# Will this change to a Trainium2 kernel pass its check?

The kernel runs 3 model parts in a row (switch, bloom560, glmedge) on the 8 cores of one Trainium2 chip. It is written with Tile and Bass and kept as a source tree under src/, which a build step joins into one file. The check builds it, runs it in the instruction-level simulator with the race detector on, and compares the outputs with a reference. The source before the change passes.

## The change

~~~diff
--- a/src/bloom560/outproj.py
+++ b/src/bloom560/outproj.py
@@ -21,7 +21,7 @@
     return ticks
 def norm(k, ticks):
     nc, a, pe, v, s, dve, act = k.nc, k.a, k.pe, k.nc.vector, k.nc.scalar, k.dve, k.act
-    warm(k, 3, 12)
+    warm(k, 3, 8)
     for i, (lo, hi) in enumerate(HALVES):
         pe.wait(v, ticks[i])
         last = v.bn_stats(out=a.st2[:, i, :], in_=a.ps[:, lo:hi])
@@ -37,16 +37,16 @@
     dve.wait(nc.tensor, first)
     act.wait(nc.tensor, second)
     ready = {}
-    for odd, bank, eng in ((0, 2, v), (1, 7, s)):
-        zt = a.bank(bank, dtype=BF)
-        for t in range(odd, KT, 2):
-            last = nc.tensor.transpose(zt[:, 64 * (t - odd) : 64 * (t - odd) + 128], a.z3[:, t::KT], a.ident[:])
+    for tiles, bank, eng in (((1, 4, 7), 7, s), ((0, 2, 3, 5, 6), 2, v)):
+        zt = a.bank(bank, dtype=BF).rearrange("p (i t) -> p i t", t=128)
+        for i, t in enumerate(tiles):
+            last = nc.tensor.transpose(zt[:, i, :], a.z3[:, t::KT], a.ident[:])
         pe.wait(eng, pe(last))
-        for t in range(odd, KT, 2):
-            tile, out, g, b = zt[:, 64 * (t - odd) : 64 * (t - odd) + 128], a.h3t[:, t, :], a.gm2f[:, t : t + 1], a.bm2f[:, t : t + 1]
-            if odd:
-                ready[t] = act, act(s.activation(out, tile, ACTF.Identity, bias=b, scale=g))
+        for i, t in enumerate(tiles):
+            out, g, b = a.h3t[:, t, :], a.gm2f[:, t : t + 1], a.bm2f[:, t : t + 1]
+            if eng is s:
+                ready[t] = act, act(s.activation(out, zt[:, i, :], ACTF.Identity, bias=b, scale=g))
             else:
-                ready[t] = dve, dve(v.tensor_scalar(out, tile, g, b, op0=ALU.mult, op1=ALU.add))
+                ready[t] = dve, dve(v.tensor_scalar(out, zt[:, i, :], g, b, op0=ALU.mult, op1=ALU.add))
     return ready
 
--- a/src/bloom560/sections.py
+++ b/src/bloom560/sections.py
@@ -54,7 +54,7 @@
         outproj.begin(k)
         warm(k, 2, 7)
         ticks = outproj.project(k)
-        k.pe.wait(nc.sync, ticks[1])
+        k.pe.wait(nc.sync, ticks[-1])
         loaded = glm_load.load_gate_up(k) | {"g": gain}
         ready = outproj.norm(k, ticks)
         glm_front.own_rows(k)
--- a/src/common/kernel.py
+++ b/src/common/kernel.py
@@ -13,8 +13,9 @@
         self.act, self.dve = Counter(tc, "act", nc.scalar), Counter(tc, "dve", nc.vector)
         self.pid = nc.vector.partition_id()
         self.half = self.pid % 2
+        self.half_t = nc.tensor.partition_id() % 2
     def find_half(self):
-        self.half_t, self.half_s = self.nc.tensor.partition_id() % 2, self.nc.scalar.partition_id() % 2
+        self.half_s = self.nc.scalar.partition_id() % 2
     def find_index(self):
         self.pid_sp = self.nc.sync.partition_id()
         self.half_sp = self.pid_sp % 2
--- a/src/common/warm.py
+++ b/src/common/warm.py
@@ -3,13 +3,14 @@
     out = k.a.bank(bank) if isinstance(bank, int) else bank
     for _ in range(n):
         k.nc.tensor.matmul(out, k.a.zeros[:, 0:128], k.a.zeros[:], start=True, stop=True)
-def touch(k, pe="", act="", dve="", bank=7):
+def touch(k, pe="", act="", dve="", bank=7, spare=6):
     nc, column = k.nc, k.a.first_column
     for name in pe.split():
         nc.tensor.matmul(k.a.bank(bank)[0:1, 0:1], column(name), k.a.zeros[:, 0:1], start=True, stop=True)
-    for names, eng, c in ((act, nc.scalar, k.act), (dve, nc.vector, k.dve)):
-        for name in names.split():
-            last = eng.activation(column(name), k.a.zeros[:, 0:1], ACTF.Copy) if eng is nc.scalar else eng.memset(column(name), 0.0)
-        if names:
-            c.wait(eng, c(last))
+    for names, eng, c, row in ((act, nc.scalar, k.act, 0), (dve, nc.vector, k.dve, 32)):
+        cells = [column(name) for name in names.split()] + [k.a.bank(spare)[row : row + 1, 0:1]]
+        for cell in cells:
+            rows = slice(0, 128) if cell.shape[0] == 128 else slice(row, row + 1)
+            last = eng.activation(cell, k.a.zeros[rows, 0:1], ACTF.Copy) if eng is nc.scalar else eng.memset(cell, 0.0)
+        c.wait(eng, c(last))
 
--- a/src/glmedge/sections.py
+++ b/src/glmedge/sections.py
@@ -9,7 +9,7 @@
         dve="ps gate3 hid3 part3",
     ):
         k.nc.scalar.preload_act_table_set("silu_and_others")
-        touch(k, pe="w3g own3 y1b", act="x4 gate3 part3")
+        touch(k, pe="w3g own3 y1b", act="x4 gate3 part3", spare=4)
         mlp.residual(k)
         warm(k, 3, 11)
         turned = mlp.turn(k)
@@ -18,7 +18,7 @@
         mlp.down(k, mlp.gate_up(k, turned))
 def finish(k):
     with section(k, "glm_sum", pe="ps same16 parts3 zeros", act="ps zeros y2b", dve="ps y2b"):
-        touch(k, pe="same16", act="y2b")
+        touch(k, pe="same16", act="y2b", spare=4)
         warm(k, 3, 12)
         k.pe.wait(k.nc.sync, mlp.add_up(k))
 
--- a/src/switch/sections.py
+++ b/src/switch/sections.py
@@ -16,10 +16,10 @@
         pool=constants.ALL + " gx2 bx2 wext2 v1 mix1",
     ):
         nc.scalar.preload_act_table_set(LN_EXP)
+        k.find_half()
         first = constants.begin(k)
         k.pool.wait(nc.tensor, first)
-        warm(k, 3, 14)
-        k.find_half()
+        warm(k, 3, 10)
         got_x = front.load_x(k, 0)
         got_c = columns.direct(k, a.ga1, "switch_g_a", 6)
         got_w = qkv.load_w(k, (qkv.K,))
@@ -106,7 +106,7 @@
         outproj.begin(k)
         rest(k, "mix1")
         bloom_load.load_up(k, (0, 1))
-        touch(k, pe="wo1", act="sent", dve="h1", bank=6)
+        touch(k, pe="wo1", act="sent", dve="h1", bank=6, spare=5)
         ticks = outproj.project(k)
         outproj.select(k, ticks)
         finished(k, k.act, "sent")
~~~

## Review

The change alters touch, the place of half_t, the transposes in outproj.norm and a wait on the sync queue. The first question is where touch, warm and section are called.

~~~text
$ grep -rnE 'touch\(|warm\(|section\(|find_half|half_t|half_s\b' src
src/bloom560/sections.py:12:    with section(
src/bloom560/sections.py:18:        touch(k, pe="comb", act="z2t", dve="y0b z2")
src/bloom560/sections.py:24:    with section(
src/bloom560/sections.py:32:        touch(k, pe="wqkv2", act="qa2 vt2 v2 p2", dve="k2 qb2 s2 mix2")
src/bloom560/sections.py:34:        warm(k, 3, 9)
src/bloom560/sections.py:44:    with section(
src/bloom560/sections.py:51:        touch(k, pe="wo2 wu2_0 wu2_3 wu2_6 wu2_2 wu2_7 wd2_0 wd2_1", act="hid2", dve="z3 h3t")
src/bloom560/sections.py:55:        warm(k, 2, 7)
src/bloom560/sections.py:69:        warm(k, 3, 10)
src/bloom560/front.py:7:    warm(k, 4, 9)
src/bloom560/outproj.py:24:    warm(k, 3, 12)
src/bloom560/prepare.py:46:    warm(k, 3, 4)
src/switch/sections.py:11:    with section(
src/switch/sections.py:21:        warm(k, 3, 14)
src/switch/sections.py:22:        k.find_half()
src/switch/sections.py:92:        warm(k, 0, 4)
src/switch/sections.py:95:    with section(
src/switch/sections.py:109:        touch(k, pe="wo1", act="sent", dve="h1", bank=6)
src/switch/sections.py:117:    with section(
src/switch/sections.py:124:        touch(k, pe="compact", act="hc relu1", dve="hid1")
src/switch/sections.py:125:        warm(k, 5, 2)
src/switch/sections.py:132:        warm(k, 5, 3)
src/switch/route.py:16:    warm(k, 6, 9)
src/switch/outproj.py:46:    warm(k, 6, 9)
src/switch/attention.py:46:        half = k.half_s if on_act else k.half
src/switch/qkv.py:14:    return k.a.w_raw[:, m, t, bass.ds(k.half_t * 64, 128)]
src/switch/qkv.py:51:    for head, at in ((0, k.half_s * 64), (1, 64 - k.half_s * 64)):
src/common/warm.py:2:def warm(k, bank, n):
src/common/warm.py:6:def touch(k, pe="", act="", dve="", bank=7):
src/common/order.py:19:def section(k, name, **uses):
src/common/kernel.py:16:    def find_half(self):
src/common/kernel.py:17:        self.half_t, self.half_s = self.nc.tensor.partition_id() % 2, self.nc.scalar.partition_id() % 2
src/glmedge/sections.py:5:    with section(
src/glmedge/sections.py:12:        touch(k, pe="w3g own3 y1b", act="x4 gate3 part3")
src/glmedge/sections.py:14:        warm(k, 3, 11)
src/glmedge/sections.py:17:        warm(k, 3, 3)
src/glmedge/sections.py:20:    with section(k, "glm_sum", pe="ps same16 parts3 zeros", act="ps zeros y2b", dve="ps y2b"):
src/glmedge/sections.py:21:        touch(k, pe="same16", act="y2b")
src/glmedge/sections.py:22:        warm(k, 3, 12)
~~~

The grep listed the call sites: touch is called in switch, bloom560 and glmedge sections, and half_t is read in switch/qkv.py line 14. The next question is how src/common/order.py builds section and what waits it puts around its body.

~~~text
$ cat -n src/common/order.py | sed -n '1,80p'
1	from contextlib import contextmanager
2	class Counter:
3	    def __init__(self, tc, name, engine):
4	        self.sem, self.engine, self.n = tc.alloc_semaphore(name), engine, 0
5	        self.seen = {}
6	    def __call__(self, ins, by=1):
7	        ins.then_inc(self.sem, by)
8	        self.n += by
9	        return self.n
10	    def wait(self, engine, tick):
11	        if tick > self.seen.get(engine, 0):
12	            engine.wait_ge(self.sem, tick)
13	            self.seen[engine] = tick
14	    def reset(self):
15	        self.n, self.seen = 0, {}
16	def finished(k, counter, *names):
17	    k.early.setdefault((counter.sem, counter.n), []).extend(getattr(k.a, x)[:] for x in names)
18	@contextmanager
19	def section(k, name, **uses):
20	    counters = dict(pe=k.pe, act=k.act, dve=k.dve, pool=k.pool)
21	    for c in counters.values():
22	        c.reset()
23	    k.stream.reset()
24	    k.early, done = {}, {}
25	    with k.tc.tile_critical(name=name, done=done):
26	        yield
27	        for which, names in uses.items():
28	            c = counters[which]
29	            assert c.n, (name, which)
30	            done.setdefault((c.sem, c.n), []).extend(getattr(k.a, x)[:] for x in names.split())
31	        for key, tensors in (*k.early.items(), *k.stream.done.items()):
32	            done.setdefault(key, []).extend(tensors)
~~~

The grep showed that bloom560/sections.py calls touch three times with the default bank 7, which the change pairs with a spare bank 6. The question is what runs in each of those sections before and after touch.

~~~text
$ cat -n src/bloom560/sections.py | sed -n '1,80p'
1	from src.bloom560 import attention, front, load, mlp, outproj, prepare
2	from src.common.kernel import ACTF
3	from src.common.norm import LN_EXP
4	from src.common.order import finished, section
5	from src.common.stream import rest
6	from src.common.warm import touch, warm
7	from src.glmedge import front as glm_front
8	from src.glmedge import load as glm_load
9	from src.glmedge import mlp as glm_mlp
10	from src.switch import combine
11	def begin(k):
12	    with section(
13	        k, "bloom_norm",
14	        pe="ps comb back_in ident z2 zeros",
15	        act="ps zeros y0b mv2 z2t",
16	        dve="y0b st2 mv2 z2 qa2 qb2 v2",
17	    ):
18	        touch(k, pe="comb", act="z2t", dve="y0b z2")
19	        k.act.wait(k.nc.scalar, k.act(k.nc.scalar.activation(k.a.y0b[:, 767:768], k.a.zeros[:, 0:1], ACTF.Copy)))
20	        front.norm(k, *combine.combine(k))
21	        finished(k, k.dve, "z2t", "ps")
22	        prepare.pad(k)
23	def attend(k):
24	    with section(
25	        k, "bloom_attention",
26	        pe="ps ident vrows wraw2 ba2 wext2 bx2 wqkv2 zall2_0 zall2_1 vt2 qa2 qb2 k2 p2 pt2 v2 nat2 zeros",
27	        act="ps zeros bias2 qa2 vt2 v2 s2 negm2 p2 pt2 mix2",
28	        dve="ps cols bias2 qb2 k2 alibi2 negm2 s2 pt2 rec2 nat2 mix2",
29	        pool="strip3",
30	    ):
31	        glm_front.constants(k)
32	        touch(k, pe="wqkv2", act="qa2 vt2 v2 p2", dve="k2 qb2 s2 mix2")
33	        biases = prepare.biases(k)
34	        warm(k, 3, 9)
35	        rest(k, "z2t")
36	        load.load_up(k, (6,))
37	        k.dve.wait(k.nc.sync, biases)
38	        load.load_up(k, (2, 7))
39	        load.load_row_biases(k)
40	        load.load_down(k, range(4))
41	        attention.attention(k, biases)
42	def feed(k):
43	    nc = k.nc
44	    with section(
45	        k, "bloom_mlp",
46	        pe="ps zeros ones brow2 ident y0b got2 wo2 z3 h3t hid2 y1b " + " ".join(f"wd2_{i}" for i in range(8)),
47	        act="ps zeros mv2 shift2 z3 h3t gm2f bm2f hid2 cols r3",
48	        dve="g3 g3f w3u",
49	    ):
50	        gain = glm_load.load_gain(k)
51	        touch(k, pe="wo2 wu2_0 wu2_3 wu2_6 wu2_2 wu2_7 wd2_0 wd2_1", act="hid2", dve="z3 h3t")
52	        rest(k, "mix2")
53	        late = load.load_down(k, range(4, 8))
54	        outproj.begin(k)
55	        warm(k, 2, 7)
56	        ticks = outproj.project(k)
57	        k.pe.wait(nc.sync, ticks[1])
58	        loaded = glm_load.load_gate_up(k) | {"g": gain}
59	        ready = outproj.norm(k, ticks)
60	        glm_front.own_rows(k)
61	        finished(k, k.dve, "own3")
62	        gelu = mlp.up(k, ready)
63	        finished(k, k.pe, *(f"wu2_{i}" for i in range(8)))
64	        k.pe.wait(nc.sync, k.pe.n)
65	        glm_load.load_down(k)
66	        nc.scalar.preload_act_table_set(LN_EXP)
67	        glm_mlp.fold(k, loaded, "gate", range(8))
68	        done = mlp.down(k, gelu, late)
69	        warm(k, 3, 10)
70	        glm_front.scale(k, *glm_front.round_rows(k, done))
71	        finished(k, k.dve, *"ps st2 mv2 shift2 z3 h3t gm2f bm2f junk3 r3 strip3 w3g z4".split())
72	        glm_mlp.fold(k, loaded, "up", range(8))
~~~

The question is how outproj in bloom560 begins, projects and normalizes, and which banks it gives to z3 transposes and to HALVES.

~~~text
$ cat -n src/bloom560/outproj.py | sed -n '1,60p'
1	from src.bloom560.config import EPS, KT
2	from src.common.arena import BF
3	from src.common.kernel import ACTF, ALU
4	from src.common.warm import warm
5	HALVES = ((0, 512), (512, 1024))
6	def row_bias(k, i, lo, start=False):
7	    return k.nc.tensor.matmul(k.a.ps[:, lo : lo + 512], k.a.ones[0:1, :], k.a.brow2[0:1, i, lo : lo + 512], start=start, stop=False, skip_group_check=True)
8	def begin(k):
9	    nc, a = k.nc, k.a
10	    for lo, _ in HALVES:
11	        row_bias(k, 0, lo, start=True)
12	    for lo, hi, at in ((0, 512, 0), (512, 768, 512), (768, 1024, 0)):
13	        nc.tensor.matmul(a.ps[:, lo:hi], a.ident[:], a.y0b[:, at : at + hi - lo], start=False, stop=False, skip_group_check=True)
14	def project(k):
15	    nc, a = k.nc, k.a
16	    ticks = []
17	    for lo, hi in HALVES:
18	        for r in range(8):
19	            last = nc.tensor.matmul(a.ps[:, lo:hi], a.got2[:, r, :], a.wo2[:, r, lo:hi], start=False, stop=r == 7, skip_group_check=True)
20	        ticks.append(k.pe(last))
21	    return ticks
22	def norm(k, ticks):
23	    nc, a, pe, v, s, dve, act = k.nc, k.a, k.pe, k.nc.vector, k.nc.scalar, k.dve, k.act
24	    warm(k, 3, 12)
25	    for i, (lo, hi) in enumerate(HALVES):
26	        pe.wait(v, ticks[i])
27	        last = v.bn_stats(out=a.st2[:, i, :], in_=a.ps[:, lo:hi])
28	    dve.wait(v, dve(last))
29	    dve.wait(s, dve(v.bn_aggr(out=a.mv2[:], in_=a.st2[:, 0:2, :])))
30	    act.wait(s, act(s.activation(a.mv2[:, 1:2], a.mv2[:, 1:2], ACTF.Ln, bias=EPS)))
31	    rstd = act(s.activation(a.mv2[:, 1:2], a.mv2[:, 1:2], ACTF.Exp, scale=-0.5))
32	    act.wait(v, rstd)
33	    shift = dve(v.scalar_tensor_tensor(a.shift2[:], a.mv2[:, 0:1], -1.0, a.mv2[:, 1:2], op0=ALU.mult, op1=ALU.mult))
34	    first = dve(v.tensor_scalar(a.z3[:, 0:512], a.ps[:, 0:512], a.mv2[:, 0:1], a.mv2[:, 1:2], op0=ALU.subtract, op1=ALU.mult))
35	    dve.wait(s, shift)
36	    second = act(s.activation(a.z3[:, 512:1024], a.ps[:, 512:1024], ACTF.Identity, bias=a.shift2[:], scale=a.mv2[:, 1:2]))
37	    dve.wait(nc.tensor, first)
38	    act.wait(nc.tensor, second)
39	    ready = {}
40	    for odd, bank, eng in ((0, 2, v), (1, 7, s)):
41	        zt = a.bank(bank, dtype=BF)
42	        for t in range(odd, KT, 2):
43	            last = nc.tensor.transpose(zt[:, 64 * (t - odd) : 64 * (t - odd) + 128], a.z3[:, t::KT], a.ident[:])
44	        pe.wait(eng, pe(last))
45	        for t in range(odd, KT, 2):
46	            tile, out, g, b = zt[:, 64 * (t - odd) : 64 * (t - odd) + 128], a.h3t[:, t, :], a.gm2f[:, t : t + 1], a.bm2f[:, t : t + 1]
47	            if odd:
48	                ready[t] = act, act(s.activation(out, tile, ACTF.Identity, bias=b, scale=g))
49	            else:
50	                ready[t] = dve, dve(v.tensor_scalar(out, tile, g, b, op0=ALU.mult, op1=ALU.add))
51	    return ready
~~~

The Bloom feed section calls mlp.up(k, ready) after norm, with glm_front.own_rows between them. The question is which banks mlp.up writes, in which order it reads the ready ticks, and whether it touches banks 2 and 7 that the transposes use.

~~~text
$ cat -n src/bloom560/mlp.py | sed -n '1,80p'
1	from src.bloom560.config import FT, KT
2	from src.bloom560.outproj import HALVES, row_bias
3	from src.common.columns import turned
4	from src.common.kernel import ACTF
5	def up(k, ready):
6	    nc, a, pe, act, s = k.nc, k.a, k.pe, k.act, k.nc.scalar
7	    ticks = []
8	    for g in range(FT // 4):
9	        bank = a.bank(3 + g % 4)
10	        if g >= 4:
11	            act.wait(nc.tensor, ticks[g - 4])
12	        for m in range(4 * g, 4 * g + 4):
13	            for t in range(KT):
14	                if g == 0:
15	                    ready[t][0].wait(nc.tensor, ready[t][1])
16	                w = getattr(a, f"wu2_{t}")
17	                last = nc.tensor.matmul(bank[:, 128 * (m % 4) : 128 * (m % 4) + 128], w[:, 128 * m : 128 * m + 128], a.h3t[:, t, :], start=t == 0, stop=t == KT - 1)
18	        pe.wait(s, pe(last))
19	        for m in range(4 * g, 4 * g + 4):
20	            last = s.activation(a.hid2[:, m, :], bank[:, 128 * (m % 4) : 128 * (m % 4) + 128], ACTF.Gelu_apprx_tanh, bias=turned(a, "bloom560_b_up", m))
21	        ticks.append(act(last))
22	    return ticks
23	def down(k, ticks, late):
24	    nc, a = k.nc, k.a
25	    done = []
26	    for lo, hi in HALVES:
27	        row_bias(k, 1, lo)
28	        for m in range(FT):
29	            k.act.wait(nc.tensor, ticks[m // 4])
30	            if lo == 0 and m % 4 == 0 and m // 4 in late:
31	                nc.tensor.wait_ge(*late[m // 4])
32	            w = getattr(a, f"wd2_{m // 4}")
33	            last = nc.tensor.matmul(a.ps[:, lo:hi], a.hid2[:, m, :], w[:, m % 4, lo:hi], start=False, stop=m == FT - 1, skip_group_check=True)
34	        done.append(k.pe(last))
35	    return done
~~~

The transposes of outproj.norm fit: three tiles in bank 7 and five in bank 2, and HALVES has two entries so ticks[-1] is ticks[1]. The open hazard is the new PSUM write of touch in banks 6, 5 and 4. What does the present touch do?

~~~text
$ cat -n src/common/warm.py | sed -n '1,20p'
1	from src.common.kernel import ACTF
2	def warm(k, bank, n):
3	    out = k.a.bank(bank) if isinstance(bank, int) else bank
4	    for _ in range(n):
5	        k.nc.tensor.matmul(out, k.a.zeros[:, 0:128], k.a.zeros[:], start=True, stop=True)
6	def touch(k, pe="", act="", dve="", bank=7):
7	    nc, column = k.nc, k.a.first_column
8	    for name in pe.split():
9	        nc.tensor.matmul(k.a.bank(bank)[0:1, 0:1], column(name), k.a.zeros[:, 0:1], start=True, stop=True)
10	    for names, eng, c in ((act, nc.scalar, k.act), (dve, nc.vector, k.dve)):
11	        for name in names.split():
12	            last = eng.activation(column(name), k.a.zeros[:, 0:1], ACTF.Copy) if eng is nc.scalar else eng.memset(column(name), 0.0)
13	        if names:
14	            c.wait(eng, c(last))
~~~

In switch dispatch the spare is bank 5. Which ticks stand before outproj writes it?

~~~text
$ cat -n src/switch/outproj.py | sed -n '1,65p'
1	from src.common.arena import BF
2	from src.common.kernel import ACTF, ALU
3	from src.common.norm import mean_square
4	from src.common.warm import warm
5	from src.switch.config import D, EPS
6	WIDE = ((0, 512), (512, 768))
7	def begin(k):
8	    for lo, hi in WIDE:
9	        k.nc.tensor.matmul(k.a.ps[:, lo:hi], k.a.ident[:], k.a.xo[:, lo:hi], start=True, stop=False)
10	def project(k):
11	    nc, a = k.nc, k.a
12	    ticks = []
13	    for lo, hi in WIDE:
14	        for r in range(8):
15	            last = nc.tensor.matmul(a.ps[:, lo:hi], a.got1[:, r, :], a.wo1[:, r, lo:hi], start=False, stop=r == 7)
16	        ticks.append(k.pe(last))
17	    return ticks
18	def select(k, ticks):
19	    nc, a, pe, act, dve = k.nc, k.a, k.pe, k.act, k.dve
20	    v, s = nc.vector, nc.scalar
21	    pe.wait(s, ticks[0])
22	    squared = act(mean_square(nc, s, a.junk_s[:, 0:512], a.ps[:, 0:512], D, a.rr[:, 0:1]))
23	    act.wait(v, squared)
24	    cast = [dve(v.tensor_copy(a.h1[:, 0:512], a.ps[:, 0:512]))]
25	    pe.wait(v, ticks[1])
26	    cast.append(dve(v.tensor_copy(a.h1[:, 512:D], a.ps[:, 512:D])))
27	    dve.wait(s, cast[1])
28	    act.wait(v, act(mean_square(nc, s, a.junk_s[:, 512:D], a.ps[:, 512:D], D, a.rr[:, 1:2])))
29	    dve.wait(s, dve(v.tensor_scalar(a.rr[:, 0:1], a.rr[:, 0:1], a.rr[:, 1:2], EPS, op0=ALU.add, op1=ALU.add)))
30	    act.wait(s, act(s.activation(a.rr[:, 0:1], a.rr[:, 0:1], ACTF.Ln)))
31	    rstd = act(s.activation(a.rr[:, 0:1], a.rr[:, 0:1], ACTF.Exp, scale=-0.5))
32	    for (lo, hi), tick in zip(WIDE, cast):
33	        dve.wait(nc.tensor, tick)
34	        for h in range(2):
35	            last = nc.tensor.matmul(a.ps[:, 1024 * (h + 1) + lo : 1024 * (h + 1) + hi], a.sel[:, h, :], a.h1[:, lo:hi], start=True, stop=True)
36	    pe(last)
37	    act.wait(v, rstd)
38	    dve.wait(v, dve(v.tensor_copy(a.rhl[:, 0:1], a.rr[:, 0:1])))
39	    dve.wait(nc.tensor, dve(v.tensor_tensor(a.rhl[:, 1:2], a.rr[:, 0:1], a.rhl[:, 0:1], op=ALU.subtract)))
40	    for h in range(2):
41	        last = nc.tensor.matmul(a.bank(6)[:, 2 * h : 2 * h + 2], a.sel[:, h, :], a.rhl[:], start=True, stop=True)
42	    pe.wait(v, pe(last))
43	    copied = dve(v.tensor_copy(a.rr[:, 2:6], a.bank(6)[:, 0:4]))
44	    dve.wait(v, copied)
45	    dve.wait(nc.tensor, copied)
46	    warm(k, 6, 9)
47	    terms = a.rr[:, 2:6].rearrange("p (h t) -> p h t", t=2)
48	    scaled = dve(v.tensor_tensor(a.rr[:, 6:8], terms[:, :, 0], terms[:, :, 1], op=ALU.add))
49	    for eng, c, h in ((s, act, 0), (v, dve, 1)):
50	        dve.wait(eng, scaled)
51	        rows, scale = a.ps[:, 1024 * (h + 1) : 1024 * (h + 1) + D], a.rr[:, 6 + h : 7 + h]
52	        c(s.activation(a.sent[:, h, :], rows, ACTF.Copy, scale=scale) if eng is s else v.tensor_scalar_mul(a.sent[:, h, :], rows, scale))
~~~

In glmedge, touch takes spare bank 4. Which waits does the tensor engine make before bank 4 is written?

~~~text
$ cat -n src/glmedge/mlp.py | sed -n '1,80p'
1	from src.common.arena import BF
2	from src.common.kernel import ACTF, ALU
3	from src.glmedge.config import FT, KT
4	BANKS = (0, 1, 2, 7)
5	def fold(k, loaded, name, tiles):
6	    a, v, dve = k.a, k.nc.vector, k.dve
7	    if "g" in loaded:
8	        for ticket in loaded.pop("g"):
9	            v.wait_ge(*ticket)
10	        dve.wait(v, dve(v.tensor_copy(a.g3f[:], a.g3[:])))
11	    for ticket in loaded.pop(name, ()):
12	        v.wait_ge(*ticket)
13	    w = a.w3g if name == "gate" else a.w3u
14	    for t in tiles:
15	        last = v.tensor_scalar_mul(w[:, 0, t, :], w[:, 0, t, :], a.g3f[:, 0, t : t + 1])
16	    dve.wait(v, dve(last))
17	    for t in tiles:
18	        last = v.scalar_tensor_tensor(w[:, 0, t, :], w[:, 1, t, :], a.g3f[:, 1, t : t + 1], w[:, 0, t, :], op0=ALU.mult, op1=ALU.add)
19	    dve(last)
20	def turn(k):
21	    nc, a, act = k.nc, k.a, k.act
22	    ticks = []
23	    for half, bank in enumerate((5, 6)):
24	        out = a.bank(bank, dtype=BF)[:, 0:512]
25	        for t in range(4):
26	            last = nc.tensor.transpose(out[:, 128 * t : 128 * t + 128], a.x4n[:, 4 * half + t :: KT], a.ident[:])
27	        k.pe.wait(nc.scalar, k.pe(last))
28	        ticks.append(act(nc.scalar.copy(a.x4[:, 4 * half : 4 * half + 4, :], out.rearrange("p (k r) -> p k r", k=4))))
29	    return ticks
30	def gate_up(k, turned):
31	    nc, a, pe, v, s, dve, act = k.nc, k.a, k.pe, k.nc.vector, k.nc.scalar, k.dve, k.act
32	    hid = a.hid3[:].rearrange("p m t -> p (m t)")
33	    ticks = []
34	    for i, w in enumerate((a.w3g, a.w3u)):
35	        for first, n in ((0, 4), (4, 2)):
36	            for m in range(first, first + n):
37	                out = a.bank(3 + 2 * i + first // 4)[:, 128 * (m % 4) : 128 * (m % 4) + 128]
38	                for t in range(KT):
39	                    act.wait(nc.tensor, turned[i or t // 4])
40	                    last = nc.tensor.matmul(out, w[:, 0, t, 128 * m : 128 * m + 128], a.x4[:, t, :], start=t == 0, stop=t == KT - 1)
41	            tick = pe(last)
42	            pe.wait(v if i else s, tick)
43	            lo, hi = 128 * first, 128 * (first + n)
44	            if i == 0:
45	                gate = act(s.activation(a.gate3[:, lo:hi], a.bank(3 + first // 4)[:, 0 : hi - lo], ACTF.Silu))
46	            else:
47	                act.wait(v, gate)
48	                ticks.append(dve(v.tensor_tensor(hid[:, lo:hi], a.gate3[:, lo:hi], a.bank(5 + first // 4)[:, 0 : hi - lo], op=ALU.mult)))
49	    return ticks
50	def residual(k):
51	    a = k.a
52	    for n in range(4):
53	        k.nc.tensor.matmul(a.bank(BANKS[n]), a.own3[0:32, :], a.y1b[0:32, 512 * (n % 2) : 512 * (n % 2) + 512], start=True, stop=False)
54	def down(k, hid):
55	    nc, a, pe = k.nc, k.a, k.pe
56	    for n in range(4):
57	        for m in range(FT):
58	            k.dve.wait(nc.tensor, hid[m // 4])
59	            last = nc.tensor.matmul(a.bank(BANKS[n]), a.hid3[:, m, :], a.wd3[:, m, 512 * n : 512 * n + 512], start=False, stop=m == FT - 1)
60	        eng, c, copy = (nc.vector, k.dve, nc.vector.tensor_copy) if n % 2 else (nc.scalar, k.act, nc.scalar.copy)
61	        pe.wait(eng, pe(last))
62	        c(copy(a.part3[:, 512 * n : 512 * n + 512], a.bank(BANKS[n])))
63	def add_up(k):
64	    nc, a, pe = k.nc, k.a, k.pe
65	    for n in range(4):
66	        cols, out = slice(512 * n, 512 * n + 512), a.bank(BANKS[n])[0:16, :]
67	        tick = pe(nc.tensor.matmul(out, a.same16[:], a.parts3[:, cols], start=True, stop=True))
68	        eng, c, copy = (nc.vector, k.dve, nc.vector.tensor_copy) if n % 2 else (nc.scalar, k.act, nc.scalar.copy)
69	        pe.wait(eng, tick)
70	        c(copy(a.y2b[0:16, cols], out))
71	    return tick
~~~

The glmedge touch calls with spare 4 were seen in the diff only. The question is which counters the two sections declare for ps and in which order touch, residual, turn and gate_up run.

~~~text
$ cat -n src/glmedge/sections.py | sed -n '1,30p'
1	from src.common.order import section
2	from src.common.warm import touch, warm
3	from src.glmedge import mlp
4	def feed(k):
5	    with section(
6	        k, "glm_mlp",
7	        pe="ps w3g w3u x4n x4 own3 y1b hid3 wd3 zeros ident",
8	        act="ps zeros gate3 part3 x4",
9	        dve="ps gate3 hid3 part3",
10	    ):
11	        k.nc.scalar.preload_act_table_set("silu_and_others")
12	        touch(k, pe="w3g own3 y1b", act="x4 gate3 part3")
13	        mlp.residual(k)
14	        warm(k, 3, 11)
15	        turned = mlp.turn(k)
16	        k.pe.wait(k.nc.sync, k.pe.n)
17	        warm(k, 3, 3)
18	        mlp.down(k, mlp.gate_up(k, turned))
19	def finish(k):
20	    with section(k, "glm_sum", pe="ps same16 parts3 zeros", act="ps zeros y2b", dve="ps y2b"):
21	        touch(k, pe="same16", act="y2b")
22	        warm(k, 3, 12)
23	        k.pe.wait(k.nc.sync, mlp.add_up(k))
~~~

In glm_mlp the tensor engine writes bank 4 at mlp.py lines 37 to 40 after act.wait on turned, and no wait on dve was seen before hid in down. The new vector memset hits bank 4, row 32. The question is which docs lines describe the rules of tile_critical.

~~~text
$ grep -rnE '[Rr]ace|tile_critical' docs
(library or docs, not printed)
~~~

docs/SKILL.md line 168 pointed to the Critical sections part of programming-models/02-tile.md. What does that page say about accesses inside one tile_critical?

~~~text
$ grep -rnE '[Cc]ritical section|tile_critical.*(order|wait|sync)|inside (a|the) .*critical|first.*in the (section|critical)' docs/trainium-docs/programming-models/02-tile.md
(library or docs, not printed)
~~~

The grep of 02-tile.md lines 116 to 128 said that Tile puts no waits among the instructions of the body. How does a section with done behave at entry?

~~~text
$ cat -n docs/trainium-docs/programming-models/02-tile.md | sed -n '116,165p'
(library or docs, not printed)
~~~

Page 02-tile.md answered the question: with done, Tile makes body instructions wait for earlier work on their tensors but adds no waits between them. So in glm_mlp the body itself has to order the new vector write and PE's write to bank 4 against each other, and gate_up shows no wait on dve before bank 4.

## Verdict

1. touch now always writes a spare PSUM cell: scalar at row 0, vector at row 32, even when no dve names are given. Its c.wait holds only the writing engine, and Tile puts no waits among the instructions of a section's body.
2. Closed: bloom_mlp. Bank 6 follows waits on ready ticks of act and dve (mlp.py 14-15).
3. Closed: switch_dispatch. Bank 5 follows cast, which follows squared on scalar (outproj.py 22-35).
4. In glm_sum, BANKS is 0, 1, 2, 7 and warm uses 3, so the spare is likely free.
5. Transposes: three and five tiles fit their banks, and mlp.up waits on the ticks. ticks[-1] equals ticks[1].
6. half_t moves to Kernel.__init__, like pid. The partition_id code was not read, so this stays open, at low weight.
7. Fires: glm_mlp, spare 4. Vector clears row 32, column 0 of bank 4. Gate_up (mlp.py 34-40) writes bank 4 over all rows for first=4 after act.wait(turned) alone; turn makes scalar wait on pe. The scalar cell is covered, the vector cell is not. The first dve wait of PE, in down, comes later. The vector write and the matmul are unordered: data race.

Forecast: data race.

## The check

~~~text
tile_stack_switch_bloom560_glmedge.py: 40 modules, 1699 lines
E   concourse.bass_interp.WorkerRaceCondition: Worker process crashed during simulation: 2 (exit code 1), 3 (exit code 1), 4 (exit code 1), 5 (exit code 1), 6 (exit code 1), 7 (exit code 1), 8 (exit code 1)
E   Worker 2 raised bass_rust.PsumBankConflict: PSUM bank conflict (core 1): PE WRITE(ps) and the earlier DVE WRITE(ps) both use PSUM bank 4, partitions 32-63, and nothing orders them: the earlier instruction is DVE instruction #285 and engine PE is only synchronized with DVE instructions through #268. Two engines may not access one 2048-byte PSUM bank within the same 32-partition quadrant at the same time, reads included and whether or not their bytes overlap (here partitions 32-32 on DVE and 0-127 on PE): the bank is one single-ported RAM per partition and the hardware does not arbitrate. On trn2 the NEFF runs to completion and NRT reports TRAINIUM_NC_ERROR_TYPE_PSUM_COLLISION (NRT_EXEC_COMPLETED_WITH_ERR, code 1004), a colliding read can return corrupted data and a colliding Activation or DVE write is mostly dropped; measured for every pairing of a PE write, an Activation read or write and a DVE read or write in one block, clean across quadrants and across banks. Order the two with a semaphore wait, or put them on different banks. (neuron-cc's scheduler fences such pairs, in a pas
E   Prior Instruction I-3439 : DVE Memset wait:S[load1]>=80 out=[dt.float32@ps_set+133120:[[4096, 1], [1, 1]]] mode=Const constant=0  update:S[dve]++1 layer=timed_kernel
E   Current Instruction I-3508 :  PE Matmult out=[dt.float32@ps_set+2048:[[4096, 128], [1, 128]]] in=[dt.bfloat16@timed_kernel/x4_248_set:[[1024, 128], [1, 128]], dt.bfloat16@timed_kernel/w3g_237_set+512:[[12288, 128], [1, 128]]] start_tensor_calc=True stop_tensor_calc=False tile_size=(128, 128) tile_position=(0, 0)  layer=timed_kernel
E   Prior WRITE AP: PhysicalAccessPattern(ap=[[4096, 1], [1, 1]], offset=133120, dtype=dt.float32, dynamic_ap_info=None, memref='ps', memsetref='ps_set', shape_register=None, bass_ap=None)
E   Current WRITE AP: PhysicalAccessPattern(ap=[[4096, 128], [1, 128]], offset=2048, dtype=dt.float32, dynamic_ap_info=None, memref='ps', memsetref='ps_set', shape_register=None, bass_ap=None)
E   Prior Instruction Traceback:
E     File "test_sim_stack_switch_bloom560_glmedge.py", line 1161, in test_tile_stack_switch_bloom560_glmedge
E       _rtest()
E     File "test_sim_stack_switch_bloom560_glmedge.py", line 867, in test_tile_stack_switch_bloom560_glmedge
E       _ret = tile_stack_switch_bloom560_glmedge_kernel(tc, ins, outs)
E     File "src/main.py:29, in tile_stack_switch_bloom560_glmedge_kernel
E       schedule__run(k)
E     File "src/schedule.py:29, in schedule__run
E       glmedge_sections__feed(k)
E     File "src/glmedge/sections.py:12, in glmedge_sections__feed
E       common_warm__touch(k, pe="w3g own3 y1b", act="x4 gate3 part3", spare=4)
E     File "src/common/warm.py:14, in common_warm__touch
E       last = eng.activation(cell, k.a.zeros[rows, 0:1], common_kernel__ACTF.Copy) if eng is nc.scalar else eng.memset(cell, 0.0)
E   Current Instruction Traceback:
E     File "test_sim_stack_switch_bloom560_glmedge.py", line 1161, in test_tile_stack_switch_bloom560_glmedge
E       _rtest()
E     File "test_sim_stack_switch_bloom560_glmedge.py", line 867, in test_tile_stack_switch_bloom560_glmedge
E       _ret = tile_stack_switch_bloom560_glmedge_kernel(tc, ins, outs)
E     File "src/main.py:29, in tile_stack_switch_bloom560_glmedge_kernel
E       schedule__run(k)
E     File "src/schedule.py:29, in schedule__run
E       glmedge_sections__feed(k)
E     File "src/glmedge/sections.py:18, in glmedge_sections__feed
E       glmedge_mlp__down(k, glmedge_mlp__gate_up(k, turned))
E     File "src/glmedge/mlp.py:40, in glmedge_mlp__gate_up
E       last = nc.tensor.matmul(out, w[:, 0, t, 128 * m : 128 * m + 128], a.x4[:, t, :], start=t == 0, stop=t == glmedge_config__KT - 1)
E   (The other workers' errors are in this exception's `raised`, and on stderr.)
1 failed
~~~

## Finding the cause

The run named PE WRITE(ps) in bank 4 at mlp.py line 40 against the DVE Memset of touch from glmedge/sections.py line 12, on core 1. Which other workers does check.log name?

~~~text
$ grep -rnE 'PSUM bank conflict|Race|glmedge_sections|Prior Instruction I|Current Instruction I' check.log
(57 lines in all)
~~~

The diff and the output together place touch at line 12 of glmedge/sections.py. The question is how lines 11 to 18 stand now and where a tensor wait on dve can stand before gate_up.

~~~text
$ cat -n src/glmedge/sections.py | sed -n '1,30p'
1	from src.common.order import section
2	from src.common.warm import touch, warm
3	from src.glmedge import mlp
4	def feed(k):
5	    with section(
6	        k, "glm_mlp",
7	        pe="ps w3g w3u x4n x4 own3 y1b hid3 wd3 zeros ident",
8	        act="ps zeros gate3 part3 x4",
9	        dve="ps gate3 hid3 part3",
10	    ):
11	        k.nc.scalar.preload_act_table_set("silu_and_others")
12	        touch(k, pe="w3g own3 y1b", act="x4 gate3 part3", spare=4)
13	        mlp.residual(k)
14	        warm(k, 3, 11)
15	        turned = mlp.turn(k)
16	        k.pe.wait(k.nc.sync, k.pe.n)
17	        warm(k, 3, 3)
18	        mlp.down(k, mlp.gate_up(k, turned))
19	def finish(k):
20	    with section(k, "glm_sum", pe="ps same16 parts3 zeros", act="ps zeros y2b", dve="ps y2b"):
21	        touch(k, pe="same16", act="y2b", spare=4)
22	        warm(k, 3, 12)
23	        k.pe.wait(k.nc.sync, mlp.add_up(k))
~~~

The output names line 14 of common/warm.py as the vector Memset. The question is what touch now does with the dve counter, so that the tick the tensor engine has to wait for is known.

~~~text
$ cat -n src/common/warm.py | sed -n '1,20p'
1	from src.common.kernel import ACTF
2	def warm(k, bank, n):
3	    out = k.a.bank(bank) if isinstance(bank, int) else bank
4	    for _ in range(n):
5	        k.nc.tensor.matmul(out, k.a.zeros[:, 0:128], k.a.zeros[:], start=True, stop=True)
6	def touch(k, pe="", act="", dve="", bank=7, spare=6):
7	    nc, column = k.nc, k.a.first_column
8	    for name in pe.split():
9	        nc.tensor.matmul(k.a.bank(bank)[0:1, 0:1], column(name), k.a.zeros[:, 0:1], start=True, stop=True)
10	    for names, eng, c, row in ((act, nc.scalar, k.act, 0), (dve, nc.vector, k.dve, 32)):
11	        cells = [column(name) for name in names.split()] + [k.a.bank(spare)[row : row + 1, 0:1]]
12	        for cell in cells:
13	            rows = slice(0, 128) if cell.shape[0] == 128 else slice(row, row + 1)
14	            last = eng.activation(cell, k.a.zeros[rows, 0:1], ACTF.Copy) if eng is nc.scalar else eng.memset(cell, 0.0)
15	        c.wait(eng, c(last))
~~~

The message lists workers 2 to 8, that is cores 1 to 7, as crashed, and warm.py line 15 has the vector memset counted by dve but waited for by vector itself. Does a tensor wait on that dve tick, placed before gate_up at glmedge/sections.py line 18, let the kernel pass?

The message names a PE write to PSUM bank 4, partitions 0-127, and an earlier DVE Memset at row 32 of that bank, with nothing ordering them. The change made touch (warm.py lines 10-15) write a spare cell from both engines even when dve is empty, and glmedge/sections.py line 12 sets spare=4. The DVE memset increments dve, but c.wait at warm.py line 15 makes DVE itself wait. PE reaches bank 4 at mlp.py line 40 with first=4 after act.wait on turned, which covers the scalar cell at row 0 through the scalar order and says nothing of DVE. The first dve wait of PE in this section is in down, after bank 4 was written. PE was therefore synchronized with DVE through #268, and the memset is #285.

~~~diff
--- a/src/glmedge/sections.py
+++ b/src/glmedge/sections.py
@@ -15,6 +15,7 @@
         turned = mlp.turn(k)
         k.pe.wait(k.nc.sync, k.pe.n)
         warm(k, 3, 3)
+        k.dve.wait(k.nc.tensor, k.dve.n)
         mlp.down(k, mlp.gate_up(k, turned))
 def finish(k):
     with section(k, "glm_sum", pe="ps same16 parts3 zeros", act="ps zeros y2b", dve="ps y2b"):
~~~

The kernel passes likely. PE waits for the dve tick of the memset before gate_up, so bank 4 is ordered; the memset waits for nothing that PE does later in the section. The scalar cell stays covered by turned, and glm_sum leaves bank 4 to touch.

~~~text
tile_stack_switch_bloom560_glmedge.py: 40 modules, 1700 lines
Relative error of output 0 in the simulator: 4.361e-03
Relative error of output 1 in the simulator: 7.084e-03
Relative error of output 2 in the simulator: 8.276e-03
1 passed
~~~

## Why

In src/common/warm.py the changed touch makes DVE clear one PSUM cell even when no dve names are given. For the glm_mlp section, src/glmedge/sections.py line 12 places that cell in bank 4 of ps, row 32. The clear increments dve, but touch has DVE itself wait for it. PE writes bank 4 at src/glmedge/mlp.py line 40 after waiting on act for turned, which does not order the DVE clear. The check reported this pair as a PSUM bank conflict inside a WorkerRaceCondition. Adding one PE wait on dve before gate_up, with the rest of the change kept, passed.

In glm_mlp, PE's bank 4 write failed when an earlier DVE write there was unordered with it, and held with no such DVE write before it or with PE first waiting on that write's dve tick.

Read before the verdict: src/common/order.py:1-80, src/bloom560/sections.py:1-80, src/bloom560/outproj.py:1-60, src/bloom560/mlp.py:1-80, src/common/warm.py:1-20, src/switch/outproj.py:1-65, src/glmedge/mlp.py:1-80, src/glmedge/sections.py:1-30, docs/trainium-docs/programming-models/02-tile.md:116-165.
